# Will this change to a Trainium2 kernel pass its check?

The kernel runs 3 model parts in a row (gemma, jetmoe, whisper) on the 8 cores of one Trainium2 chip. It is written with Tile and Bass and kept as a source tree under src/, which a build step joins into one file. The check builds it, runs it in the instruction-level simulator with the race detector on, and compares the outputs with a reference. The source before the change passes.

## The change

~~~diff
--- a/src/common/plan.py
+++ b/src/common/plan.py
@@ -17,8 +17,7 @@
 JETMOE = {
     "ring": (0, 90112),
     "hs_all": (90112, 11264),
-    "s_ahead": (106496, 512),
-    "mine2": (105472, 1024),
+    "mine1": (105472, 1024),
     "mine0": (159744, 1536),
     "xT": (110592, 16384),
     "recv": (126976, 8192),
@@ -50,9 +49,9 @@
     "w_gate_piped": (0, 2, 4), "w_up_piped": (1, 3, 5),
     "y2": (6, 5), "row_z": (0, 0, 0, 1), "sum_z": (7, 2, 7, 0),
 }
-DOWN_BANKS = ((0, 3), (3, 3), (6, 3), (9, 3), (12, 2), (14, 2))
+DOWN_BANKS = ((0, 3), (3, 3), (6, 3), (9, 1), (10, 3), (13, 3))
 CUT_BANKS = ({"vector": 0, "scalar": 1}, {"vector": 2, "scalar": 3}, {"vector": 4, "scalar": 5})
-AHEAD_BANKS = (((6, 0, 6, None),), ((7, 0, 2, None), (6, 2, 2, 0)), ((7, 0, 6, 1),))
+AHEAD_BANKS = ((6, "vector"), (7, "scalar"))
 WHISPER_BANKS = {
     "columns": 0, "qkv_rows": 1, "qkv_gb": (5, 7), "x_own": 6,
     "qk": 6, "v": 7, "qk_turned": 5, "qkc_turned": 7,
@@ -67,9 +66,9 @@
 KV_BANKS_BESIDE_SCORES = [6, 7]
 check_apart([JETMOE[r] for r in ("ws", "early", "late")], [GEMMA[r] for r in ("hid0", "h2", "wo")])
 check_apart([WHISPER["x"], *WHISPER_LOADED], DENSE.values())
-check_apart([JETMOE[r] for r in ("mine0", "mine2")], [*DENSE.values(), *(WHISPER[r] for r in WHISPER)])
-check_apart([JETMOE[r] for r in ("x", "ws", "rows", "keep", "s_ahead", "recv", "early", "hs_all")], DENSE.values())
+check_apart([JETMOE[r] for r in ("mine0", "mine1")], [*DENSE.values(), *(WHISPER[r] for r in WHISPER)])
+check_apart([JETMOE[r] for r in ("x", "ws", "rows", "keep", "recv", "early", "hs_all")], DENSE.values())
 check_apart([JETMOE["x"]], [WHISPER[r] for r in WHISPER])
-check_apart([JETMOE[r] for r in ("x", "ws", "rows", "keep", "s_ahead", "recv", "early")], WHISPER_EARLY.values())
+check_apart([JETMOE[r] for r in ("x", "ws", "rows", "keep", "recv", "early")], WHISPER_EARLY.values())
 assert GEMMA_Y == JETMOE["x"]
 
--- a/src/jetmoe/ahead.py
+++ b/src/jetmoe/ahead.py
@@ -1,7 +1,7 @@
-from src.common.base import ALU, I32, N_CORES, P, ts
+from src.common.base import ALU, BF16, I32, N_CORES, P, ts
 from src.common.evacuate import copy
-from src.common.matmul import accumulate
-from src.jetmoe.config import DSL, E, FIRST, NEXT_D, PARTS, REST, UA
+from src.common.matmul import accumulate, turn
+from src.jetmoe.config import AHEAD, DSL, E, FIRST, GROUPS, NEXT_D, REST, UA
 def make_spread(k):
     pool, at = k.nc.gpsimd, k.space.used["early"]
     index = k.tile("early", "row_index", [E + 1, P], I32)
@@ -33,6 +33,14 @@
         k.nc.vector.scalar_tensor_tensor(
             k.weigh_ahead[:, u, :], ps[:, 0, :], 16.0 * u, k.gate_of[:], ALU.is_equal, ALU.mult
         )
+def turn_rest(k, bank):
+    first, n = GROUPS[-1]
+    def products():
+        ps = k.bank(bank(), [AHEAD, n, P], BF16)
+        blocks = [k.ahead_cut[:, first + a, :] for a in range(n)]
+        k.last = turn(k.nc, [ps[:, a, :] for a in range(n)], blocks, k.const.ident)
+        return lambda: copy(k.nc, "scalar", k.ahead_send[1][:].rearrange("p (n c) -> p n c", c=P), ps[:])
+    return products
 def send_ahead(k, i):
     return k.ex.scatter(
         k.ahead_recv[i][:], k.ahead_send[i][:], "R (u r) (S f) -> S (R r) u f", sizes=dict(u=UA), announce=False
--- a/src/jetmoe/config.py
+++ b/src/jetmoe/config.py
@@ -29,20 +29,18 @@
 RING = 11
 UP_START = 10
 BLOCKS_BEFORE = 11
-GROUPS = ((0, 6), (6, 6), (12, 4))
+GROUPS = ((0, 6), (6, 4), (10, 6))
 N_GROUPS = len(GROUPS)
-PARTS = ((0, 6, 0), (6, 4, 1), (10, 6, 2))
 DOWN = (
-    [(r, 2, 0, 16) for r in range(0, 16, 2)]
-    + [(16, 3, 0, 6), (19, 3, 0, 6)]
-    + [(16, 3, 6, 6), (19, 3, 6, 6)]
-    + [(16, 3, 12, 4), (19, 2, 12, 4), (21, 1, 12, 4)]
+    [(r, 2, 0, 16) for r in range(0, 12, 2)]
+    + [(r, min(3, NF - r), 0, 10) for r in range(12, NF, 3)]
+    + [(12, 5, 10, 6), (17, 5, 10, 6)]
 )
 SPENT_FROM = len(DOWN) - RING
 RING_PARTS = (0, 2, 6, RING, 2 * N_PIECES + len(DOWN))
 BESIDE = dict(dmas=4, flight=6)
-COMPLETE = (9, 11, 14)
-SEND_BEHIND = COMPLETE[1]
+COMPLETE = (9, 9, 11)
+CUT_TIME = (8, 10)
 FSJ = FSL // 16
 DSL = D // N_CORES
 def group_columns(g):
--- a/src/jetmoe/down.py
+++ b/src/jetmoe/down.py
@@ -4,7 +4,7 @@
 from src.common.matmul import multiply_used, turn
 from src.common.plan import AHEAD_BANKS, CUT_BANKS, DOWN_BANKS
 from src.jetmoe.config import (
-    AHEAD, COMPLETE, DOWN, GROUPS, N_GROUPS, N_PIECES, NEXT_D, NF, PARTS, PER_BANK, SEND_BEHIND, SPENT_FROM, WIN,
+    AHEAD, COMPLETE, CUT_TIME, DOWN, GROUPS, N_GROUPS, N_PIECES, NF, PER_BANK, SPENT_FROM, WIN,
 )
 from src.jetmoe.plan import bank_view, block_place
 def down_place(blk):
@@ -20,19 +20,22 @@
     groups = [GROUPS[g] for g in range(N_GROUPS) if COMPLETE[g] == n]
     spans = [range(first - col, first - col + count) for first, count in groups] or [range(cols)]
     return [(a, c) for span in spans for a in range(rows) for c in span]
-def down_pieces(k, p, pieces):
+def down_pieces(k, p, pieces, between=()):
+    between, count = dict(between), 0
     seen = 0
     for n in pieces:
         row, _, col, cols = DOWN[n]
         piece = k.ring.take(k.nc.tensor, 2 * N_PIECES + n)
         order = down_order(n)
-        ends = {sum(GROUPS[g]) - 1: p.full[g] for g in range(N_GROUPS) if COMPLETE[g] == n}
+        ends = {sum(GROUPS[g]) - 1: p.full[g] for g in range(N_GROUPS - 1) if COMPLETE[g] == n}
         for a, c in order:
             fb, blk = row + a, col + c
             need = max(down_place(blk)[0], fb // PER_BANK) + 1
             if n <= COMPLETE[0] and need > seen:
                 k.nc.tensor.wait_ge(p.upped, need)
                 seen = need
+            between.pop(count, lambda: None)()
+            count += 1
             mm = down_matmul(k, piece[:, ts(a * cols + c, P)], fb, blk)
             sems = [ends[blk]] if fb == NF - 1 and blk in ends else []
             done = [p.spent] if n >= SPENT_FROM else [p.spent, k.ring.freed]
@@ -40,26 +43,20 @@
 def cut_ahead(k, p, g, name):
     nc, b = k.nc, CUT_BANKS[g][name]
     at, n = DOWN_BANKS[b]
-    getattr(nc, name).wait_ge(p.full[g], 1)
+    getattr(nc, name).wait_ge(*((p.spent, len(DOWN)) if g == N_GROUPS - 1 else (p.full[g], 1)))
     copy(nc, name, k.ahead_cut[:, at : at + n, :], bank_view(k.ps[b], n, width=AHEAD)).then_inc(p.ahead_cut, 1)
-def turn_ahead(k, p, i):
-    nc, (first, n, g) = k.nc, PARTS[i]
+def turn_ahead(k, p, g):
+    nc, (first, n) = k.nc, GROUPS[g]
     nc.tensor.wait_ge(p.ahead_cut, sum(len(CUT_BANKS[h]) for h in range(g + 1)))
-    for b, at, count, before in AHEAD_BANKS[i]:
-        if before is not None:
-            nc.tensor.wait_ge(p.ahead, ahead_banks(before))
-        rows = k.ps[b][0:AHEAD, :].bitcast(BF16)
-        blocks = [k.ahead_cut[:, first + at + a, :] for a in range(count)]
-        turn(nc, [rows[:, ts(a, P)] for a in range(count)], blocks, k.const.ident, raises=(p, [p.ahead_turned]))
-def ahead_banks(i):
-    return sum(len(banks) for banks in AHEAD_BANKS[: i + 1])
-def copy_ahead(k, p, i, n, name):
-    nc, (first, _, _) = k.nc, PARTS[i]
-    b, at, count, _ = AHEAD_BANKS[i][n]
-    getattr(nc, name).wait_ge(p.ahead_turned, ahead_banks(i - 1) + n + 1)
-    column = (first + at) * P
-    dst = k.ahead_send[0][:, column : column + count * P] if column < NEXT_D else k.ahead_send[1][:]
-    copy(nc, name, dst, k.ps[b][0:AHEAD, :].bitcast(BF16)[:, 0 : count * P]).then_inc(p.ahead, 1)
+    rows = k.ps[AHEAD_BANKS[g][0]][0:AHEAD, :].bitcast(BF16)
+    blocks = [k.ahead_cut[:, first + a, :] for a in range(n)]
+    turn(nc, [rows[:, ts(a, P)] for a in range(n)], blocks, k.const.ident, raises=(p, [p.ahead_turned]))
+def copy_ahead(k, p, g, name):
+    nc, (first, n), (b, engine) = k.nc, GROUPS[g], AHEAD_BANKS[g]
+    if name == engine:
+        getattr(nc, name).wait_ge(p.ahead_turned, g + 1)
+        dst = k.ahead_send[0][:, first * P : (first + n) * P]
+        copy(nc, name, dst, k.ps[b][0:AHEAD, :].bitcast(BF16)[:, 0 : n * P]).then_inc(p.ahead, 1)
 def cut_windows(k, p, g, name):
     nc, b = k.nc, CUT_BANKS[g][name]
     at, n = DOWN_BANKS[b]
@@ -68,34 +65,25 @@
         dst = k.yw[:, at : at + n, :, c, :]
         last = copy(nc, name, dst, src)
     last.then_inc(p.cut[g], 1)
-def cut_group(k, p, g, name, urgent=(), later=()):
-    cut_ahead(k, p, g, name)
-    for i, n in urgent:
-        copy_ahead(k, p, i, n, name)
-    cut_windows(k, p, g, name)
-    for i, n in later:
-        copy_ahead(k, p, i, n, name)
 def cut_done(k, p):
     done = {(p.cut[g], len(CUT_BANKS[g])): [k.ps[b] for b in CUT_BANKS[g].values()] for g in range(N_GROUPS)}
-    done[p.cut[N_GROUPS - 1], len(CUT_BANKS[N_GROUPS - 1])] += [k.yw, k.hid, k.const.ident]
-    done[p.ahead, ahead_banks(1)] = [k.ahead_send[0], k.ps[6]]
-    done[p.ahead, ahead_banks(2)] = [k.ahead_send[1], k.ahead_cut, k.ps[7]]
+    done[p.cut[N_GROUPS - 1], len(CUT_BANKS[N_GROUPS - 1])] += [k.yw, k.ahead_cut, k.hid, k.const.ident]
+    done[p.ahead, len(AHEAD_BANKS)] = [k.ahead_send[0], *(k.ps[b] for b, _ in AHEAD_BANKS)]
     for n in range(SPENT_FROM, len(DOWN)):
         done[p.spent, n + 1] = k.ring.holding(2 * N_PIECES + n, 2 * N_PIECES + n)
     return done
 def down_section(k, p):
     with k.sections.timed("down", cut_done(k, p)):
-        down_pieces(k, p, range(0, COMPLETE[0] + 2))
-        turn_ahead(k, p, 0)
-        down_pieces(k, p, range(COMPLETE[0] + 2, COMPLETE[1] + 2))
-        turn_ahead(k, p, 1)
-        down_pieces(k, p, range(COMPLETE[1] + 2, len(DOWN)))
-        turn_ahead(k, p, 2)
-        cut_group(k, p, 0, "vector")
-        cut_group(k, p, 1, "vector", urgent=[(1, 0)])
-        cut_group(k, p, 2, "vector")
-        cut_group(k, p, 0, "scalar", later=[(0, 0)])
-        cut_group(k, p, 1, "scalar", urgent=[(1, 1)])
-        cut_group(k, p, 2, "scalar", later=[(2, 0)])
-        k.nc.gpsimd.wait_ge(p.spent, SEND_BEHIND)
+        down_pieces(k, p, range(0, COMPLETE[0] + 1))
+        turns = {at: lambda g=g: turn_ahead(k, p, g) for g, at in enumerate(CUT_TIME)}
+        down_pieces(k, p, range(COMPLETE[0] + 1, len(DOWN)), turns)
+        for name in ("vector", "scalar"):
+            for g in (0, 1):
+                cut_ahead(k, p, g, name)
+            for g in (0, 1):
+                copy_ahead(k, p, g, name)
+            for g in (0, 1):
+                cut_windows(k, p, g, name)
+            cut_ahead(k, p, 2, name)
+            cut_windows(k, p, 2, name)
 
--- a/src/jetmoe/fallback.py
+++ b/src/jetmoe/fallback.py
@@ -5,7 +5,7 @@
 from src.common.constants import select
 from src.common.evacuate import scaled
 from src.common.exchange import gather_over_cores, sum_over_cores
-from src.common.matmul import accumulate, turn
+from src.common.matmul import turn
 from src.common.norms import rsqrt_by_root, square_sum
 from src.common.plan import DENSE
 from src.jetmoe.config import (
@@ -37,6 +37,7 @@
     nc.tensor.matmul(place[:], k.over[:], k.const.ones[0:n, 0:1], start=True, stop=True)
     k.flag = k.tile("keep", "flag", [1, 1], I32)
     nc.vector.tensor_copy(k.flag[:], place[:])
+    k.overflows = nc.values_load(k.flag[:], min_val=0, max_val=(N_CORES + 2) * E)
 class Scratch:
     def __init__(self, k):
         tile = Space(k.program.arena, "dense", DENSE, {}).tile
@@ -81,25 +82,31 @@
     dve.memset(s.eps[:], EPS)
     rsqrt_by_root(nc, s.rstd[:], s.std[:], s.ssq[:], 1.0 / D, s.eps[:])
     dve.tensor_scalar(s.h[:], s.x[:], s.rstd[:], None, ALU.mult)
-    for j in range(ND):
-        turned = s.ps[j % 2][:].bitcast(BF16)[:, 0:P]
-        turn(nc, [turned], [s.h[:].rearrange("p (q j) -> p j q", j=ND)[:, j, :]], k.const.ident)
-        scaled(nc, "vector", s.hT[:, j, :], turned, k.gT[:, j : j + 1])
+    with k.tc.For_i(0, ND, 1) as j:
+        turned, one = s.ps[0][:].bitcast(BF16)[:, 0:P], bass.ds(j, 1)
+        block = s.h[:].rearrange("p (q j) -> p j q", j=ND)[:, one, :].rearrange("p o q -> p (o q)")
+        turn(nc, [turned], [block], k.const.ident)
+        scaled(nc, "vector", s.hT[:, one, :].rearrange("p o t -> p (o t)"), turned, k.gT[:, one])
+def add_product(k, ps, lhsT, rhs):
+    k.nc.tensor.matmul(ps, lhsT, rhs, start=False, stop=True, skip_group_check=True)
+def row_of(ap, n):
+    return ap[:, bass.ds(n, 1), :].rearrange("p o c -> p (o c)")
 def project(k, s):
-    nc, n = k.nc, 2
+    nc, n, weights = k.nc, 2, []
+    places = {(m, i): s.ps[2 + 2 * m + i][:, 0:P] for m in range(2) for i in range(n)}
     with k.tc.For_i(0, NF // n, 1) as f:
         for m, name in enumerate(("w_gate", "w_up")):
             v = k.ins[name][:, :, :].rearrange("o (p j) f -> p (o j) f", p=P)
-            w = s.w[:, ts(m, ND * n * P)].rearrange("p (j f) -> p j f", j=ND)
-            k.stream.aside(nc.gpsimd, [(w, v[:, :, bass.ds(f * (n * P), n * P)])])
-            for i in range(n):
-                ps = s.ps[2 + 2 * m + i][:, 0:P]
-                accumulate(nc, ps, [(w[:, j, ts(i, P)], s.hT[:, j, :]) for j in range(ND)])
-                if m == 0:
-                    nc.scalar.activation(s.act[:, ts(i, P)], ps, ACTF.Silu)
-                else:
-                    hid = s.hid[:, bass.ds(f * n + i, 1), :].rearrange("p f t -> p (f t)")
-                    nc.vector.tensor_tensor(hid, ps, s.act[:, ts(i, P)], ALU.mult)
+            weights.append(s.w[:, ts(m, ND * n * P)].rearrange("p (j f) -> p j f", j=ND))
+            k.stream.aside(nc.gpsimd, [(weights[m], v[:, :, bass.ds(f * (n * P), n * P)])])
+        for ps in places.values():
+            nc.vector.memset(ps, 0.0)
+        with k.tc.For_i(0, ND, 1) as j:
+            for (m, i), ps in places.items():
+                add_product(k, ps, row_of(weights[m], j)[:, ts(i, P)], row_of(s.hT[:], j))
+        for i in range(n):
+            nc.scalar.activation(s.act[:, ts(i, P)], places[0, i], ACTF.Silu)
+            nc.vector.tensor_tensor(row_of(s.hid[:], f * n + i), places[1, i], s.act[:, ts(i, P)], ALU.mult)
 def project_down(k, s, part, tokens):
     nc, n = k.nc, 512
     with k.tc.For_i(0, D // n, 1) as c:
@@ -108,7 +115,9 @@
         w = s.w[:].rearrange("p (f d) -> p f d", f=NF)
         k.stream.aside(nc.gpsimd, [(w, v[:, :, cols])])
         ps = s.ps[6][:]
-        accumulate(nc, ps, [(s.hid[:, f, :], w[:, f, :]) for f in range(NF)])
+        nc.vector.memset(ps, 0.0)
+        with k.tc.For_i(0, NF, 1) as f:
+            add_product(k, ps, row_of(s.hid[:], f), row_of(w, f))
         nc.vector.tensor_scalar(s.rows[:], ps, s.weight[:], None, ALU.mult)
         k.stream.aside(nc.gpsimd, [(part[tokens, cols], s.rows[:])])
 def add_shared(k, s, part, rank, move):
--- a/src/jetmoe/order.py
+++ b/src/jetmoe/order.py
@@ -6,7 +6,8 @@
 from src.common.plan import JETMOE
 from src.common.program import Layer
 from src.jetmoe.ahead import (
-    collect_ahead, fill_table, make_spread, send_ahead, send_shared, sum_ahead, turned_pairs, weigh_ahead,
+    collect_ahead, fill_table, make_spread, send_ahead, send_shared, sum_ahead, turn_rest,
+    turned_pairs, weigh_ahead,
 )
 from src.jetmoe.combine import collect, send_rows, store, sum_rows, turn_rows
 from src.jetmoe.config import BLOCKS_BEFORE, D, E, N_GROUPS, ND, OWN, TB
@@ -113,10 +114,8 @@
     k.tc.mark_branch_hint_location("overflow", "LikelyTaken")
     k.ahead_sent = [send_ahead(k, 0)]
     k.ex.settle()
-    return k.nc.gpsimd.nop()
 def fallback(k):
-    flag = k.nc.values_load(k.flag[:], min_val=0, max_val=(N_CORES + 2) * E)
-    with k.tc.If(flag > 0, preferred_fallthrough_block=True, label="overflow"):
+    with k.tc.If(k.overflows > 0, preferred_fallthrough_block=True, label="overflow"):
         recompute_dense(k)
 def handed(k, m, tokens):
     return turned_pairs(k, m, tokens)
@@ -127,6 +126,7 @@
 def others(k, background, bank):
     steps, rows = {}, {}
     def send_rest():
+        background.settle()
         k.ahead_sent.append(send_ahead(k, 1))
     def send(g):
         background.settle()
@@ -144,6 +144,7 @@
     for g in range(N_GROUPS):
         steps[f"turn{g}"] = lambda g=g: background.play(turn_rows(k, g, bank))
         steps[f"send{g}"], steps[f"add{g}"] = (lambda g=g: send(g)), (lambda g=g: add(g))
+    steps["turn_rest"] = lambda: background.play([turn_rest(k, bank)])
     steps.update(send_rest=send_rest, send_shared=send_shared_rows, add_ahead=add_ahead, done=k.ex.settle)
     return dict(steps, open_root=lambda: open_root(k))
 def collections(k):
--- a/src/jetmoe/plan.py
+++ b/src/jetmoe/plan.py
@@ -6,7 +6,7 @@
     AHEAD, CAP, D, DSL, E, FIRST, FSJ, FSL, group_width, N_BANKS, N_GROUPS, ND, NEXT_D, NF, OWN, PIECE, REST, RING,
     STRIDE, T, TB, UA,
 )
-MINE1 = 16384
+MINE2 = 16384
 AHEAD_AT = 1920
 KEEP_JUNK = 16384
 RECV_AT = 18368
@@ -40,11 +40,12 @@
     k.ahead_out = k.tile("keep", "ahead_out", [P, DSL], at=WEIGH_AT + 2 * UA * P + 2 * DSL)
     lay("hs_all", hs_all=[P, FSJ, T])
     k.yw = k.tile("hs_all", "yw", [P, ND, 2, N_CORES, 16], at=0)
-    lay("s_ahead", s_ahead=[P, DSL])
+    k.s_ahead = k.tile("keep", "s_ahead", [P, DSL], at=WEIGH_AT + 2 * UA * P + 4 * DSL)
+    k.pair = k.tile("keep", "pair", [2 * OWN, OWN], at=WEIGH_AT + 2 * UA * P + 6 * DSL)
     k.y_recv = [k.tile("recv", f"y_recv{g}", [P, 2, group_width(g)]) for g in groups]
     k.mine = [
         k.tile(region, f"mine{g}", [OWN, group_width(g)], at=at)
-        for g, (region, at) in enumerate((("mine0", 0), ("x", MINE1), ("mine2", 0)))
+        for g, (region, at) in enumerate((("mine0", 0), ("mine1", 0), ("x", MINE2)))
     ]
     k.ps = [k.bank(i, [P, 512]) for i in range(N_BANKS)]
     k.pipe = Pipeline(k)
@@ -58,7 +59,7 @@
         alloc = k.tc.alloc_semaphore
         for name in ("blocks", "gated", "upped", "filled", "taken", "ahead_cut", "ahead_turned"):
             setattr(self, name, alloc(name))
-        self.full = [alloc(f"full{g}") for g in range(N_GROUPS)]
+        self.full = [alloc(f"full{g}") for g in range(N_GROUPS - 1)]
         steps = k.sections.listed("step", 6 + N_GROUPS)
         self.started, self.tile3, self.summed, self.sent, self.spent, self.ahead, *self.cut = steps
 
--- a/src/jetmoe/route.py
+++ b/src/jetmoe/route.py
@@ -7,7 +7,7 @@
     return columns.rearrange("p (b i) -> p i b", b=OTHERS)
 def make_constants(k):
     pool = k.nc.gpsimd
-    k.space.lay(k, "early", lower=[P, P], before=[P, E + 1], pair=[2 * OWN, OWN])
+    k.space.lay(k, "early", lower=[P, P], before=[P, E + 1])
     less_than(pool, k.lower[:], 1)
     less_than(pool, k.before[:, 0:E], ROWS)
     pool.memset(k.before[:, E : E + 1], 1.0)
--- a/src/schedule.py
+++ b/src/schedule.py
@@ -49,8 +49,7 @@
 def jetmoe_to_whisper(j, w):
     whisper.load(w)
     w.others = jetmoe.others(j, w.background, w.next_bank)
-    left = jetmoe.send_first(j)
-    whisper.beside_sends(w, left)
+    jetmoe.send_first(j)
     jetmoe.fallback(j)
     whisper.open_exchange(w)
     whisper.take_input(w, j.ex, partial(jetmoe.handed, j), lambda: jetmoe.announce_ahead(j))
--- a/src/whisper/loads.py
+++ b/src/whisper/loads.py
@@ -35,13 +35,10 @@
     w_cq = whole(k.w_cq, runs(ins["w_cq"], NK))
     k.stream.load("whisper_x", [*first, *w_qkv])
     k.stream.load("whisper_rows", rest)
-    k.k_loads = [mem[0], *halves(k.w_ck, wck)]
-    k.next_loads = [mem[1], mem[2], *w_o, mem[3], w_cq, mem[4], mem[5]]
+    k.k_loads = [mem[0], *halves(k.w_ck, wck), mem[1], *w_o, mem[2], mem[3], w_cq, mem[4], mem[5]]
     k.v_loads = halves(k.w_cv, wcv)
 def load_k(k, after):
-    k.stream.load("whisper_k", k.k_loads, after=after)
-def load_next(k, after):
-    k.stream.load("whisper_next", k.next_loads, after=after, flight=IN_FLIGHT)
+    k.stream.load("whisper_k", k.k_loads, after=after, flight=IN_FLIGHT)
 def load_late(k, after):
     ins = k.ins
     k.space.lay(k, "late", w_up=[P, NK, UP], w_down=(NM, [P, D]))
--- a/src/whisper/order.py
+++ b/src/whisper/order.py
@@ -13,7 +13,7 @@
 from src.whisper.cross_query import (
     cross_q, cross_q_products, cross_q_tiles, cross_qc_tile, fold_cq, spread_cq, swap_cq,
 )
-from src.whisper.loads import load_input, load_k, load_last, load_late, load_next, own_gain
+from src.whisper.loads import load_input, load_k, load_last, load_late, own_gain
 from src.whisper.mlp import exchange_partials, final_residual, fold_up, gather_output, mlp, reduce_columns
 from src.whisper.plan import input_tiles, remote_tiles
 from src.whisper.project import co_projection, input_columns, o_projection, residual
@@ -42,75 +42,70 @@
     constants(k)
     k.remote = remote_tiles(k)
     k.background = Background(k, kv_units(k), conflicts)
-def beside_sends(k, left):
-    for g in range(3):
-        k.others[f"turn{g}"]()
-    k.background.settle()
-    load_k(k, left)
 def open_exchange(k):
     k.ex = Exchange(k.net, [tile[:] for tile in k.remote], sends=19, lanes=1, stream="whisper", tally=True)
 def take_input(k, exchange, summands, announce):
+    warm = partial(keep_warm, k)
     k.nc.scalar.preload_act_table_set("natural_log_exp_and_others")
     x = input_columns(k, exchange, summands, announce)
     run(x, 1)
     k.lnA, out = feature_columns(k, k.rowsA, k.early_tile, "lnA", "columns")
     out()
+    warm(2, 1)
     run(x)
-    k.others["send_shared"]()
-    k.others["send0"]()
     for i in range(3):
         fold_qkv(k, i)
     k.fold_qkv.split()
-    k.background.run("T00 T01 k_bias K00a K01a")
-    spread_qkv(k)
-    k.background.run("K00b K01b")
+    warm(2, 1)
 def self_attention(k):
     run, warm, others = k.background.run, partial(keep_warm, k), k.others
     project_qkv(k, 0)
     project_qkv(k, 1)
-    load_next(k, k.mark["x"])
+    load_k(k, k.mark["x"])
+    spread_qkv(k)
     more_constants(k)
     evacuate_qk(k)
     swap_c(k)
-    others["send1"]()
     project_qkv(k, 2)
-    run("T10")
+    others["turn0"]()
     self_transposes(k)
-    run("T11")
+    others["turn1"]()
     self_scores(k, 0)
     self_scores(k, 1)
     evacuate_v(k)
-    run("T20 K10 K11 T21")
+    others["turn2"]()
+    run("T00 T01 k_bias K00 K01")
     self_softmax(k, 0)
     self_softmax(k, 1)
     self_mix_transpose(k, (0, 1))
-    run("M0")
+    run("T10 T11")
     self_mix(k, (0, 1))
     gather_mixO(k)
-    run("K20")
+    run("T20 K10")
     self_transposes_c(k)
-    run("K21")
+    run("K11 T21")
     self_scores(k, 2)
     self_softmax(k, 2)
-    run("T30 T31")
+    run("M0 K20")
     self_mix_transpose(k, (2,))
-    warm(1, 4)
+    run("K21")
     self_mix(k, (2,))
     gather_mixC(k)
+    others["turn_rest"]()
     others["open_root"]()
-    others["send_rest"]()
-    others["send2"]()
+    others["send_shared"]()
+    others["send0"]()
 def self_output(k):
     run, others = k.background.run, k.others
     row_tables(k)
     late_constants(k)
-    run("own T40 K30 K31 T41 T50 K40 K41 T51")
+    run("own T30 T31 T40 K30 K31 T41")
     k.background.settle()
     k.res1 = residual(k, k.xb, 4, 0, "res1")
-    o_projection(k, lambda: run("M2"), lambda: run("norms"))
-    run("K50 K51 M4 v_bias")
+    o_projection(k, lambda: run("K40"), lambda: run("norms"))
+    others["send1"]()
+    run("T50 K41 M2 T51 v_bias K50 K51 M4")
     fold_cq(k)
-    others["add_ahead"]()
 def value(k, f):
     k.background.run("V%d0 V%d1" % (f, f))
     k.background.settle()
@@ -120,8 +115,9 @@
     bg.settle()
     swap_k(k, 0, 4)
     swap_k(k, 4, 6)
+    others["send_rest"]()
+    others["send2"]()
     others["done"]()
-    drip(k, 1)
     cross_q_products(k)
     load_late(k, k.mark["cq"])
     spread_cq(k)
@@ -136,23 +132,21 @@
     cross_scores(k, 0)
     cross_qc_tile(k)
     cross_softmax(k, 0)
-    others["add1"]()
-    others["add2"]()
     run("V10 V11")
     bg.settle()
     swap_v(k, 0, 2)
-    drip(k, 2)
     cross_scores(k, 1)
     value(k, 2)
-    drip(k, 2)
     cross_softmax(k, 1)
     k.nc.scalar.preload_act_table_set("gelu_apprx_tanh_and_others")
     value(k, 3)
-    drip(k, 2)
+    others["add1"]()
     value(k, 4)
-    drip(k, 1)
+    others["add_ahead"]()
     cross_norm(k, 0)
+    others["add2"]()
     value(k, 5)
+    drip(k, 4)
 def cross_mixing(k):
     for g in range(2):
         for j in range(2):
@@ -165,14 +159,13 @@
     cross_mix(k, [(0, 5), (1, 5)], last=True)
     cross_out(k)
     gather_cmix(k)
-    drip(k, 1)
+    drip(k, 6)
 def cross_output(k, stores):
     warm = partial(keep_warm, k)
     warm(6, 6)
     fold_up(k, (0, 1, 2))
     co_projection(k, lambda: warm(2, 3))
     fold_up(k, (3, 4))
-    drip(k, 1)
     assert not k.drips
     load_last(k, k.mark["x2s"])
     k.background.loads += stores()
~~~

## Review

The change rewrites the piece order, bank map and semaphore counts of the down section. This look is to show how src/jetmoe/down.py pairs waits and increments before the change, and what each of cut_ahead, turn_ahead and copy_ahead touches.

~~~text
$ cat -n src/jetmoe/down.py | sed -n '1,80p'
1	import concourse.bass as bass
2	from src.common.base import BF16, N_CORES, P, ts
3	from src.common.evacuate import copy
4	from src.common.matmul import multiply_used, turn
5	from src.common.plan import AHEAD_BANKS, CUT_BANKS, DOWN_BANKS
6	from src.jetmoe.config import (
7	    AHEAD, COMPLETE, DOWN, GROUPS, N_GROUPS, N_PIECES, NEXT_D, NF, PARTS, PER_BANK, SEND_BEHIND, SPENT_FROM, WIN,
8	)
9	from src.jetmoe.plan import bank_view, block_place
10	def down_place(blk):
11	    return next((b, blk - first) for b, (first, n) in enumerate(DOWN_BANKS) if first <= blk < first + n)
12	def down_matmul(k, w, fb, blk):
13	    b, slot = down_place(blk)
14	    return multiply_used(
15	        k.nc, block_place(k.ps[b], slot), w, k.hid[:, fb, :], k.shape_reg, whole=fb == 0,
16	        start=fb == 0 and slot == 0, stop=fb == NF - 1,
17	    )
18	def down_order(n):
19	    _, rows, col, cols = DOWN[n]
20	    groups = [GROUPS[g] for g in range(N_GROUPS) if COMPLETE[g] == n]
21	    spans = [range(first - col, first - col + count) for first, count in groups] or [range(cols)]
22	    return [(a, c) for span in spans for a in range(rows) for c in span]
23	def down_pieces(k, p, pieces):
24	    seen = 0
25	    for n in pieces:
26	        row, _, col, cols = DOWN[n]
27	        piece = k.ring.take(k.nc.tensor, 2 * N_PIECES + n)
28	        order = down_order(n)
29	        ends = {sum(GROUPS[g]) - 1: p.full[g] for g in range(N_GROUPS) if COMPLETE[g] == n}
30	        for a, c in order:
31	            fb, blk = row + a, col + c
32	            need = max(down_place(blk)[0], fb // PER_BANK) + 1
33	            if n <= COMPLETE[0] and need > seen:
34	                k.nc.tensor.wait_ge(p.upped, need)
35	                seen = need
36	            mm = down_matmul(k, piece[:, ts(a * cols + c, P)], fb, blk)
37	            sems = [ends[blk]] if fb == NF - 1 and blk in ends else []
38	            done = [p.spent] if n >= SPENT_FROM else [p.spent, k.ring.freed]
39	            p.signal(mm, *(sems + done * ((a, c) == order[-1])))
40	def cut_ahead(k, p, g, name):
41	    nc, b = k.nc, CUT_BANKS[g][name]
42	    at, n = DOWN_BANKS[b]
43	    getattr(nc, name).wait_ge(p.full[g], 1)
44	    copy(nc, name, k.ahead_cut[:, at : at + n, :], bank_view(k.ps[b], n, width=AHEAD)).then_inc(p.ahead_cut, 1)
45	def turn_ahead(k, p, i):
46	    nc, (first, n, g) = k.nc, PARTS[i]
47	    nc.tensor.wait_ge(p.ahead_cut, sum(len(CUT_BANKS[h]) for h in range(g + 1)))
48	    for b, at, count, before in AHEAD_BANKS[i]:
49	        if before is not None:
50	            nc.tensor.wait_ge(p.ahead, ahead_banks(before))
51	        rows = k.ps[b][0:AHEAD, :].bitcast(BF16)
52	        blocks = [k.ahead_cut[:, first + at + a, :] for a in range(count)]
53	        turn(nc, [rows[:, ts(a, P)] for a in range(count)], blocks, k.const.ident, raises=(p, [p.ahead_turned]))
54	def ahead_banks(i):
55	    return sum(len(banks) for banks in AHEAD_BANKS[: i + 1])
56	def copy_ahead(k, p, i, n, name):
57	    nc, (first, _, _) = k.nc, PARTS[i]
58	    b, at, count, _ = AHEAD_BANKS[i][n]
59	    getattr(nc, name).wait_ge(p.ahead_turned, ahead_banks(i - 1) + n + 1)
60	    column = (first + at) * P
61	    dst = k.ahead_send[0][:, column : column + count * P] if column < NEXT_D else k.ahead_send[1][:]
62	    copy(nc, name, dst, k.ps[b][0:AHEAD, :].bitcast(BF16)[:, 0 : count * P]).then_inc(p.ahead, 1)
63	def cut_windows(k, p, g, name):
64	    nc, b = k.nc, CUT_BANKS[g][name]
65	    at, n = DOWN_BANKS[b]
66	    for c in range(N_CORES):
67	        src = bank_view(k.ps[b], n)[:, :, bass.ds(k.start_of[c], WIN)].rearrange("p a (u r) -> p a u r", u=2)
68	        dst = k.yw[:, at : at + n, :, c, :]
69	        last = copy(nc, name, dst, src)
70	    last.then_inc(p.cut[g], 1)
71	def cut_group(k, p, g, name, urgent=(), later=()):
72	    cut_ahead(k, p, g, name)
73	    for i, n in urgent:
74	        copy_ahead(k, p, i, n, name)
75	    cut_windows(k, p, g, name)
76	    for i, n in later:
77	        copy_ahead(k, p, i, n, name)
78	def cut_done(k, p):
79	    done = {(p.cut[g], len(CUT_BANKS[g])): [k.ps[b] for b in CUT_BANKS[g].values()] for g in range(N_GROUPS)}
80	    done[p.cut[N_GROUPS - 1], len(CUT_BANKS[N_GROUPS - 1])] += [k.yw, k.hid, k.const.ident]
~~~

In src/jetmoe/down.py the old turn_ahead waits on the shared counter ahead_cut at line 47, raised by cut_ahead at line 44 on whichever engine name is given. The change lets each engine run cut_ahead for groups 0 and 1 back to back. The lines of src/jetmoe/down.py showed the pairings of waits but no values for N_PIECES, PER_BANK or AHEAD. What constants and piece lists does src/jetmoe/config.py hold?

~~~text
$ cat -n src/jetmoe/config.py | sed -n '1,70p'
1	from src.common.base import cut, EIGHT, N_CORES, P
2	T = 512
3	TB = T // P
4	D = 2048
5	NEXT_D = 1280
6	ND = D // P
7	E = 8
8	F = 2816
9	NF = F // P
10	FS = 1408
11	FSL = FS // N_CORES
12	FSA, FSB = P, FSL - P
13	EPS = 1e-5
14	FIRST, REST = NEXT_D // N_CORES, (D - NEXT_D) // N_CORES
15	AHEAD = 64
16	UA = AHEAD // 16
17	OTHERS = TB - 1
18	ROWS = P // N_CORES
19	OWN = OTHERS * ROWS
20	CAP = 168
21	WIN = 32
22	STRIDE = 170
23	PER_BANK = 3
24	N_BANKS = 8
25	UNIT = 2048
26	PIECE = 2 * UNIT
27	N_PIECES = ND * F // PIECE
28	BLOCKS_PER_PIECE = PIECE // P
29	RING = 11
30	UP_START = 10
31	BLOCKS_BEFORE = 11
32	GROUPS = ((0, 6), (6, 6), (12, 4))
33	N_GROUPS = len(GROUPS)
34	PARTS = ((0, 6, 0), (6, 4, 1), (10, 6, 2))
35	DOWN = (
36	    [(r, 2, 0, 16) for r in range(0, 16, 2)]
37	    + [(16, 3, 0, 6), (19, 3, 0, 6)]
38	    + [(16, 3, 6, 6), (19, 3, 6, 6)]
39	    + [(16, 3, 12, 4), (19, 2, 12, 4), (21, 1, 12, 4)]
40	)
41	SPENT_FROM = len(DOWN) - RING
42	RING_PARTS = (0, 2, 6, RING, 2 * N_PIECES + len(DOWN))
43	BESIDE = dict(dmas=4, flight=6)
44	COMPLETE = (9, 11, 14)
45	SEND_BEHIND = COMPLETE[1]
46	FSJ = FSL // 16
47	DSL = D // N_CORES
48	def group_columns(g):
49	    first, n = GROUPS[g]
50	    return slice(first * P, (first + n) * P)
51	def group_width(g):
52	    return GROUPS[g][1] * P
53	def input_shard_spec():
54	    return {
55	        **cut("w_gate w_up w_down", EIGHT, None, None),
56	        **cut("w_sg w_su w_sd", None, EIGHT),
57	    }
~~~

The printed down.py does not say where ahead_cut, ahead_send, yw and hid lie. How does src/jetmoe/plan.py place them, at which offsets of keep do the neighbours of the new s_ahead and pair lie, and which kind of semaphore is each counter?

~~~text
$ cat -n src/jetmoe/plan.py | sed -n '1,80p'
1	from functools import partial
2	from src.common.base import F32, N_CORES, P
3	from src.common.sections import Signals
4	from src.common.stream import Ring
5	from src.jetmoe.config import (
6	    AHEAD, CAP, D, DSL, E, FIRST, FSJ, FSL, group_width, N_BANKS, N_GROUPS, ND, NEXT_D, NF, OWN, PIECE, REST, RING,
7	    STRIDE, T, TB, UA,
8	)
9	MINE1 = 16384
10	AHEAD_AT = 1920
11	KEEP_JUNK = 16384
12	RECV_AT = 18368
13	WEIGH_AT = 20832
14	def place_tiles(k):
15	    lay, groups = partial(k.space.lay, k), range(N_GROUPS)
16	    lay("xT", xT=[P, ND, T])
17	    lay("ws", ws=[P, 2, ND, FSL])
18	    k.free("xT", "ws")
19	    lay("x", F32, sg=[P, NF, CAP])
20	    k.free("x")
21	    lay("x", y=[P, TB, D])
22	    lay("xT", hid=[P, NF, CAP])
23	    k.y_send = [k.tile("ws", f"y_send{g}", [P, 2, group_width(g)]) for g in groups]
24	    lay("rows", hT=[P, ND, CAP], hsT=[P, 2, T], hs_last=[P, FSL])
25	    lay("keep", wsd=[P, FSJ, DSL])
26	    lay("keep", F32, sg_s=[P, FSL], sg_last=[P, FSL])
27	    lay("keep", hs=(2, [P, FSL]), s_send=[P, TB, DSL], sx=[P, D])
28	    k.junk = k.tile("keep", "junk", [P, D], at=KEEP_JUNK)
29	    lay("early", gates=[P, TB, E])
30	    k.ring = Ring(k.tc, [k.tile("ring", f"ring{i}", [P, PIECE]) for i in range(RING)])
31	    at = AHEAD_AT
32	    k.ahead_cut = k.tile("rows", "ahead_cut", [P, ND, AHEAD], at=at)
33	    at += 2 * ND * AHEAD
34	    k.ahead_send = [k.tile("rows", "ahead0", [AHEAD, NEXT_D], at=at)]
35	    k.ahead_send += [k.tile("rows", "ahead1", [AHEAD, D - NEXT_D], at=at + 2 * NEXT_D)]
36	    k.ahead_recv = [k.tile("keep", "ahead_recv0", [P, UA, FIRST], at=RECV_AT)]
37	    k.ahead_recv += [k.tile("keep", "ahead_recv1", [P, UA, REST], at=RECV_AT + 2 * UA * FIRST)]
38	    k.weigh_ahead = k.tile("keep", "weigh_ahead", [P, UA, P], at=WEIGH_AT)
39	    k.x_ahead = k.tile("keep", "x_ahead", [P, DSL], at=WEIGH_AT + 2 * UA * P)
40	    k.ahead_out = k.tile("keep", "ahead_out", [P, DSL], at=WEIGH_AT + 2 * UA * P + 2 * DSL)
41	    lay("hs_all", hs_all=[P, FSJ, T])
42	    k.yw = k.tile("hs_all", "yw", [P, ND, 2, N_CORES, 16], at=0)
43	    lay("s_ahead", s_ahead=[P, DSL])
44	    k.y_recv = [k.tile("recv", f"y_recv{g}", [P, 2, group_width(g)]) for g in groups]
45	    k.mine = [
46	        k.tile(region, f"mine{g}", [OWN, group_width(g)], at=at)
47	        for g, (region, at) in enumerate((("mine0", 0), ("x", MINE1), ("mine2", 0)))
48	    ]
49	    k.ps = [k.bank(i, [P, 512]) for i in range(N_BANKS)]
50	    k.pipe = Pipeline(k)
51	def block_place(bank, slot):
52	    return bank[:, slot * STRIDE : slot * STRIDE + CAP]
53	def bank_view(bank, n, at=0, width=CAP):
54	    return bank[:, 0 : n * STRIDE].rearrange("p (a s) -> p a s", s=STRIDE)[:, :, at : at + width]
55	class Pipeline(Signals):
56	    def __init__(self, k):
57	        super().__init__()
58	        alloc = k.tc.alloc_semaphore
59	        for name in ("blocks", "gated", "upped", "filled", "taken", "ahead_cut", "ahead_turned"):
60	            setattr(self, name, alloc(name))
61	        self.full = [alloc(f"full{g}") for g in range(N_GROUPS)]
62	        steps = k.sections.listed("step", 6 + N_GROUPS)
63	        self.started, self.tile3, self.summed, self.sent, self.spent, self.ahead, *self.cut = steps
~~~

The region table that the change edits was printed as a fragment. What are the full region tables of src/common/plan.py, and which regions of JETMOE, GEMMA, DENSE and WHISPER share bytes with keep, mine1, x and early?

~~~text
$ cat -n src/common/plan.py | sed -n '1,76p'
1	from src.common.arena import check_apart
2	CONST = (210688, 1568)
3	GEMMA = {
4	    "h2": (0, 18432),
5	    "hid0": (18432, 18432),
6	    "hid1": (36864, 18432),
7	    "hid2": (55296, 18432),
8	    "hid3": (73728, 18432),
9	    "wo": (92160, 9216),
10	    "wr": (101376, 9216),
11	    "w0": (110592, 24576),
12	    "w1": (135168, 24576),
13	    "w2": (159744, 24576),
14	    "keep": (184320, 26368),
15	}
16	GEMMA_Y = (162176, 18432)
17	JETMOE = {
18	    "ring": (0, 90112),
19	    "hs_all": (90112, 11264),
20	    "s_ahead": (106496, 512),
21	    "mine2": (105472, 1024),
22	    "mine0": (159744, 1536),
23	    "xT": (110592, 16384),
24	    "recv": (126976, 8192),
25	    "rows": (135168, 8064),
26	    "ws": (143232, 11264),
27	    "early": (154496, 5248),
28	    "x": (162176, 18432),
29	    "late": (180608, 3712),
30	    "keep": (184320, 23808),
31	}
32	DENSE = {"w": (0, 24576), "hid": (110592, 11264), "x": (65728, 16384)}
33	WHISPER_LOADED = [(32768, 32960), (86208, 3904)]
34	WHISPER = {
35	    "remote": (0, 32768),
36	    "first": (32768, 57344),
37	    "memT": (90112, 15360),
38	    "late": (106496, 28672),
39	    "wide": (143232, 15744),
40	    "work": (180608, 22080),
41	    "x": (208128, 2560),
42	    "gain": (212256, 32),
43	}
44	WHISPER_EARLY = {"early": (110592, 16384)}
45	GEMMA_BANKS = {
46	    "xT": (0, 1, 6), "rot": 7, "k": 2, "v": 3, "q": (4, 5),
47	    "scores": 6, "turned": 1, "mix": 7,
48	    "gain": (2, 3), "y": (2, 3), "row_y": 1, "row_x": 1, "sum_y": 0, "sum_x": 6, "x1T": 0, "r2": 6,
49	    "w_gate": (4, 2), "w_up": (5, 3),
50	    "w_gate_piped": (0, 2, 4), "w_up_piped": (1, 3, 5),
51	    "y2": (6, 5), "row_z": (0, 0, 0, 1), "sum_z": (7, 2, 7, 0),
52	}
53	DOWN_BANKS = ((0, 3), (3, 3), (6, 3), (9, 3), (12, 2), (14, 2))
54	CUT_BANKS = ({"vector": 0, "scalar": 1}, {"vector": 2, "scalar": 3}, {"vector": 4, "scalar": 5})
55	AHEAD_BANKS = (((6, 0, 6, None),), ((7, 0, 2, None), (6, 2, 2, 0)), ((7, 0, 6, 1),))
56	WHISPER_BANKS = {
57	    "columns": 0, "qkv_rows": 1, "qkv_gb": (5, 7), "x_own": 6,
58	    "qk": 6, "v": 7, "qk_turned": 5, "qkc_turned": 7,
59	    "self_scores": (6, 5, 7), "self_P": 6, "self_mix": 5,
60	    "project": (5, 6), "gram": 7,
61	    "memT": (0, 1),
62	    "cq_rows": 0, "cq_gb": 5, "cq": 7, "cq_turned": 7, "cqc": 5,
63	    "scores": (0, 3), "P": (0, 1, 3, 4), "norm": 0, "mix": 2, "mix_c": 5,
64	    "up_gb": 4, "x2_turned": 7, "up": (0, 1, 2, 3, 4), "ln3": 6, "down": (7, 5, 0), "reduce": 4,
65	}
66	KV_BANKS = [2, 3, 4]
67	KV_BANKS_BESIDE_SCORES = [6, 7]
68	check_apart([JETMOE[r] for r in ("ws", "early", "late")], [GEMMA[r] for r in ("hid0", "h2", "wo")])
69	check_apart([WHISPER["x"], *WHISPER_LOADED], DENSE.values())
70	check_apart([JETMOE[r] for r in ("mine0", "mine2")], [*DENSE.values(), *(WHISPER[r] for r in WHISPER)])
71	check_apart([JETMOE[r] for r in ("x", "ws", "rows", "keep", "s_ahead", "recv", "early", "hs_all")], DENSE.values())
72	check_apart([JETMOE["x"]], [WHISPER[r] for r in WHISPER])
73	check_apart([JETMOE[r] for r in ("x", "ws", "rows", "keep", "s_ahead", "recv", "early")], WHISPER_EARLY.values())
74	assert GEMMA_Y == JETMOE["x"]
~~~

The printed lines and the change place s_ahead at keep offset 20832+1024+1024=22880 (512 bytes) and pair at 20832+1024+1536=23392 (96 bytes), inside the 23808 bytes of keep, and WHISPER work ends at 202688, which is keep offset 18368. The listed steps spent, ahead and cut come from sections.listed in plan.py line 62. How does src/common/sections.py enter a timed section, and what does Signals.signal raise?

~~~text
$ cat -n src/common/sections.py | sed -n '1,80p'
1	class Sections:
2	    def __init__(self, tc):
3	        self.tc, self.held = tc, {}
4	    def listed(self, kind, n):
5	        held = self.held.setdefault(kind, [])
6	        while len(held) < n:
7	            held.append(self.tc.alloc_semaphore(f"{kind}{len(held)}"))
8	        return held[:n]
9	    def counted(self, name, kind, n):
10	        return Section(self.tc, name, self.listed(kind, n))
11	    def timed(self, name, done):
12	        return self.tc.tile_critical(name=name, done={at: [tile[:] for tile in tiles] for at, tiles in done.items()})
13	class Signals:
14	    def __init__(self):
15	        self.owed = []
16	    def signal(self, instruction, *sems):
17	        queue = [*self.owed, *sems]
18	        if queue:
19	            instruction.then_inc(queue[0], 1)
20	        self.owed = queue[1:]
21	class Section:
22	    def __init__(self, tc, name, sems):
23	        self.tc, self.name, self.sems, self.done = tc, name, sems, {}
24	        self.count = [0] * len(sems)
25	    def __enter__(self):
26	        self.guard = self.tc.tile_critical(name=self.name, done=self.done)
27	        self.marker = self.guard.__enter__()
28	        return self
29	    def __exit__(self, *error):
30	        return self.guard.__exit__(*error)
31	    def mark(self, instruction, n, tiles=(), by=1):
32	        instruction.then_inc(self.sems[n], by)
33	        self.count[n] += by
34	        at = self.sems[n], self.count[n]
35	        self.done.setdefault(at, []).extend(tile[:] for tile in tiles)
36	        return at
37	    def wait(self, engine, *marks):
38	        for sem, value in marks:
39	            engine.wait_ge(sem, value)
~~~

In sections.py, signal defers owed raises to the next instruction, so full1 comes before spent of piece 9. The counter ahead_cut stays suspect: vector and scalar can each raise it for groups 0 and 1, with nothing that orders the group 1 raises behind the wait at 2. Do other passing sections in src wait for a partial count of a counter that two engines raise, such as upped or gated?

~~~text
$ grep -rnE 'wait_ge|then_inc|\.signal\(|raises=|\.mark\(|alloc_semaphore|counted\(' src
src/jetmoe/dispatch.py:56:            done.then_inc(signal, 1)
src/jetmoe/down.py:34:                k.nc.tensor.wait_ge(p.upped, need)
src/jetmoe/down.py:39:            p.signal(mm, *(sems + done * ((a, c) == order[-1])))
src/jetmoe/down.py:43:    getattr(nc, name).wait_ge(p.full[g], 1)
src/jetmoe/down.py:44:    copy(nc, name, k.ahead_cut[:, at : at + n, :], bank_view(k.ps[b], n, width=AHEAD)).then_inc(p.ahead_cut, 1)
src/jetmoe/down.py:47:    nc.tensor.wait_ge(p.ahead_cut, sum(len(CUT_BANKS[h]) for h in range(g + 1)))
src/jetmoe/down.py:50:            nc.tensor.wait_ge(p.ahead, ahead_banks(before))
src/jetmoe/down.py:53:        turn(nc, [rows[:, ts(a, P)] for a in range(count)], blocks, k.const.ident, raises=(p, [p.ahead_turned]))
src/jetmoe/down.py:59:    getattr(nc, name).wait_ge(p.ahead_turned, ahead_banks(i - 1) + n + 1)
src/jetmoe/down.py:62:    copy(nc, name, dst, k.ps[b][0:AHEAD, :].bitcast(BF16)[:, 0 : count * P]).then_inc(p.ahead, 1)
src/jetmoe/down.py:70:    last.then_inc(p.cut[g], 1)
src/jetmoe/down.py:100:        k.nc.gpsimd.wait_ge(p.spent, SEND_BEHIND)
src/jetmoe/shared.py:19:        act.then_inc(p.tile3, 1)
src/jetmoe/shared.py:20:        nc.vector.wait_ge(p.tile3, 1)
src/jetmoe/shared.py:26:        mult.then_inc(p.tile3, 1)
src/jetmoe/shared.py:33:        nc.tensor.wait_ge(p.tile3, 2)
src/jetmoe/shared.py:37:        last.then_inc(p.tile3, 1)
src/jetmoe/shared.py:38:        nc.scalar.wait_ge(p.tile3, 3)
src/jetmoe/shared.py:42:        last.then_inc(p.tile3, 1)
src/jetmoe/shared.py:53:    accumulate(k.nc, shared_down_place(k), pairs, start=False, raises=(p, [p.summed]), skip_group_check=True)
src/jetmoe/shared.py:57:        nc.scalar.wait_ge(p.summed, b + 1)
src/jetmoe/shared.py:60:            take.then_inc(p.taken, 1)
src/jetmoe/shared.py:61:            nc.scalar.wait_ge(p.taken, b + 1)
src/jetmoe/shared.py:63:        take.then_inc(p.sent, 1)
src/jetmoe/plan.py:58:        alloc = k.tc.alloc_semaphore
src/jetmoe/routed.py:28:    wait = k.nc.tensor.wait_ge
src/jetmoe/routed.py:37:    wait = k.nc.tensor.wait_ge
src/jetmoe/routed.py:45:            k.nc.tensor.wait_ge(p.sent, b)
src/jetmoe/routed.py:49:    p.up.run([(j, f) for f in range(NF)], {(j, NF - 1): lambda: k.nc.tensor.wait_ge(p.sent, TB)})
src/jetmoe/routed.py:55:        nc.scalar.wait_ge(p.filled, b + 1)
src/jetmoe/routed.py:56:        nc.scalar.activation(k.sg[:, PER_BANK * b : PER_BANK * b + n, :], bank_view(k.ps[b], n), ACTF.Silu).then_inc(
src/jetmoe/routed.py:64:        nc.vector.wait_ge(p.filled, N_BANKS + b + 1)
src/jetmoe/routed.py:65:        nc.vector.tensor_tensor(k.hid[:, sl, :], bank_view(k.ps[b], n), k.sg[:, sl, :], ALU.mult).then_inc(
src/whisper/mlp.py:91:    with k.sections.counted("partial_sums", "step", 3) as s:
src/whisper/mlp.py:96:            summed.append(s.mark(last, 0, [k.hid, k.w_down[-1], *dn] if b == 2 else ()))
src/whisper/mlp.py:100:            s.mark(copy(nc, engine, k.y3[:, lo:hi, :], dn[b][:]), n, [k.y3, dn[b]])
src/gemma/mlp.py:31:    with k.sections.counted(f"gate_up{n}", "step", 3) as s:
src/gemma/mlp.py:36:            multiplied.append(s.mark(last, pe, read if multiplied else ()))
src/gemma/mlp.py:39:        s.wait(nc.scalar, s.mark(scaled_gate, dve, [ps["w_gate"]]))
src/gemma/mlp.py:41:        activated = s.mark(activation, act, [gate])
(61 lines in all)
~~~

The grep shows then_inc calls at lines 56 and 65 of src/jetmoe/routed.py, but cuts off the counters that line 56 and line 65 raise. In src/jetmoe/routed.py, which engines raise gated and upped?

~~~text
$ cat -n src/jetmoe/routed.py | sed -n '1,80p'
1	from src.common.base import ACTF, ALU
2	from src.common.matmul import multiply_used
3	from src.common.stream import Reader
4	from src.jetmoe.config import BLOCKS_BEFORE, BLOCKS_PER_PIECE, N_BANKS, N_PIECES, ND, NF, PER_BANK, TB, UP_START
5	from src.jetmoe.dispatch import evacuate_gathered
6	from src.jetmoe.plan import bank_view, block_place
7	from src.jetmoe.shared import shared_activate, shared_down_products, shared_turn, take_shared_rows
8	class Projection:
9	    def __init__(self, k, p, phase):
10	        self.k, self.p, self.phase = k, p, phase
11	        self.weights = Reader(k.ring, k.nc.tensor, p, phase * N_PIECES, N_PIECES, BLOCKS_PER_PIECE)
12	    def run(self, order, before=()):
13	        k, p, before = self.k, self.p, dict(before)
14	        for j, f in order:
15	            w = self.weights.block(j * NF + f)
16	            before.pop((j, f), lambda: None)()
17	            b, slot = divmod(f, PER_BANK)
18	            mm = multiply_used(
19	                k.nc, block_place(k.ps[b], slot), w, k.hT[:, j, :], k.shape_reg, whole=j == 0,
20	                start=j == 0 and slot == 0, stop=j == ND - 1,
21	            )
22	            sems = [p.started] if (self.phase, j, f) == (1, 0, 0) else []
23	            if j == ND - 1 and (slot == PER_BANK - 1 or f == NF - 1):
24	                sems.append(p.filled)
25	            self.weights.used(j * NF + f, mm, *sems)
26	        assert not before
27	def gate_projection(k, p):
28	    wait = k.nc.tensor.wait_ge
29	    cuts = (0, 4 * PER_BANK, 6 * PER_BANK, NF)
30	    order = [(j, f) for lo, hi in zip(cuts, cuts[1:]) for j in range(2) for f in range(lo, hi)]
31	    order += [(j, f) for j in range(2, ND) for f in range(NF)]
32	    def finish_shared():
33	        shared_turn(k, TB - 1, k.hs_last, p)
34	        wait(p.blocks, ND - 1 - BLOCKS_BEFORE)
35	    Projection(k, p, 0).run(order, {(0, cuts[1]): finish_shared, (0, cuts[2]): lambda: wait(p.tile3, 4)})
36	def up_projection_start(k, p):
37	    wait = k.nc.tensor.wait_ge
38	    freed_by_act = {(0, PER_BANK * b): lambda b=b: wait(p.gated, b + 1) for b in range(N_BANKS)}
39	    p.up.run([(j, f) for j in range(UP_START) for f in range(NF)], freed_by_act)
40	def up_projection_rest(k, p):
41	    for b in range(TB):
42	        j = UP_START + b
43	        p.up.run([(j, f) for f in range(NF - 1)])
44	        if b:
45	            k.nc.tensor.wait_ge(p.sent, b)
46	        p.up.run([(j, NF - 1)])
47	        shared_down_products(k, p, b)
48	    j = UP_START + TB
49	    p.up.run([(j, f) for f in range(NF)], {(j, NF - 1): lambda: k.nc.tensor.wait_ge(p.sent, TB)})
50	    p.up.run([(j, f) for j in range(UP_START + TB + 1, ND) for f in range(NF)])
51	def activate_gate(k, p):
52	    nc = k.nc
53	    for b in range(N_BANKS):
54	        n = min(PER_BANK, NF - PER_BANK * b)
55	        nc.scalar.wait_ge(p.filled, b + 1)
56	        nc.scalar.activation(k.sg[:, PER_BANK * b : PER_BANK * b + n, :], bank_view(k.ps[b], n), ACTF.Silu).then_inc(
57	            p.gated, 1
58	        )
59	def multiply_up(k, p):
60	    nc = k.nc
61	    for b in range(N_BANKS):
62	        n = min(PER_BANK, NF - PER_BANK * b)
63	        sl = slice(PER_BANK * b, PER_BANK * b + n)
64	        nc.vector.wait_ge(p.filled, N_BANKS + b + 1)
65	        nc.vector.tensor_tensor(k.hid[:, sl, :], bank_view(k.ps[b], n), k.sg[:, sl, :], ALU.mult).then_inc(
66	            p.upped, 1
67	        )
68	def gate_section(k, p):
69	    used = [k.hsT, k.hs_last, k.sg_last, k.rstd, k.const.ident, *k.ring.slots, k.sg, k.hT, k.gT, k.slot_rstd, *k.ps]
70	    with k.sections.timed("gate", {(p.tile3, 4): used}):
71	        shared_activate(k, TB - 1, p)
72	        evacuate_gathered(k, range(BLOCKS_BEFORE, ND - 1), signal=p.blocks)
73	        gate_projection(k, p)
74	        activate_gate(k, p)
75	def up_start_section(k, p):
76	    slots = k.ring.holding(N_PIECES, N_PIECES + (UP_START * NF - 1) // BLOCKS_PER_PIECE)
77	    with k.sections.timed("up_start", {(p.started, 1): [*slots, k.hT, *k.ps]}):
78	        p.up = Projection(k, p, 1)
79	        up_projection_start(k, p)
80	def up_section(k, p):
~~~

In routed.py upped is raised by vector and gated by scalar alone, so each partial count there has one raiser, unlike ahead_cut. The next hazard is bytes: whisper wide (143232) over y_send. Which tiles does src/whisper/loads.py place there, and when are they loaded?

~~~text
$ cat -n src/whisper/loads.py | sed -n '1,70p'
1	import concourse.bass as bass
2	from src.common.base import P, ts
3	from src.common.stream import in_steps, row, runs, tiles_of, whole
4	from src.whisper.config import CW, D, IN_FLIGHT, LAST, LATE_IN_FLIGHT, NC, NF, NK, NM, UP
5	def vectors(k):
6	    k.space.lay(k, "first", rowsA=[2, D], b_qkv=[1, 3 * CW], b_ck=[1, 320])
7	    k.space.lay(k, "first", rowsB=[4, D], rowsO=[3, CW], b_cv=[1, 320], b_cq=[1, CW], b_up=[1, UP])
8	    def rows(tile, names):
9	        return [tile], [(tile[n : n + 1], row(k.ins[s][:])) for n, s in enumerate(names.split())]
10	    qkv = [k.b_qkv], [(k.b_qkv[:, ts(n, CW)], row(k.ins["b_" + s][:])) for n, s in enumerate("qkv")]
11	    first = [rows(k.rowsA, "g_a b_a"), qkv]
12	    rest = [rows(k.b_ck, "b_ck"), rows(k.rowsB, "g_c b_c g_m b_m"), rows(k.rowsO, "b_o b_co b_down")]
13	    return first, [*rest, rows(k.b_cv, "b_cv"), rows(k.b_cq, "b_cq"), rows(k.b_up, "b_up")]
14	def own_gain(k):
15	    k.own_g = k.tile("gain", "own_g", [CW // 2, 2])
16	    mine = k.ins["g_a"][bass.ds(k.program.rank("scalar") * CW, CW)]
17	    k.stream.aside(k.nc.scalar, [(k.own_g[:], mine.rearrange("(q m) -> q m", m=2))])
18	def load_input(k):
19	    ins = k.ins
20	    heads, own = (2, [P, 5, 320]), [P, NK, CW]
21	    first, rest = vectors(k)
22	    k.space.lay(k, "first", w_qkv=(3, own), w_ck=heads, mem=(NF, [P, D]), w_oO=[P, NC, CW], w_oC=[P, 2, CW])
23	    k.space.lay(k, "first", w_cq=own, w_cv=heads)
24	    k.space.lay(k, "wide", w_coO=[P, NC, CW], w_coC=[64, 4, CW])
25	    memr = tiles_of(ins["mem"])
26	    wck, wcv = runs(ins["w_ck"], NK), runs(ins["w_cv"], NK)
27	    wo = ins["w_o"][:, :].rearrange("(i r) c -> r i c", r=320)
28	    mem = [whole(k.mem[f], memr[:, f]) for f in range(NF)]
29	    def halves(tiles, src):
30	        return [whole(t, src[:, 5 * n : 5 * n + 5]) for n, t in enumerate(tiles)]
31	    w_qkv = [whole(w, runs(ins["w_" + s], NK)) for w, s in zip(k.w_qkv, "qkv")]
32	    mid = ins["w_o"][:, :].rearrange("(i r) c -> i r c", r=320)[:, 128:192].rearrange("i (s q) c -> i s (q c)", q=2)
33	    w_o = [([k.w_oO], [(k.w_oO[:, 0::2], wo[0:128]), (k.w_oO[:, 1::2], wo[192:320])])]
34	    w_o += [([k.w_oC], [(k.w_oC[:].rearrange("p q c -> p (q c)"), mid)])]
35	    w_cq = whole(k.w_cq, runs(ins["w_cq"], NK))
36	    k.stream.load("whisper_x", [*first, *w_qkv])
37	    k.stream.load("whisper_rows", rest)
38	    k.k_loads = [mem[0], *halves(k.w_ck, wck)]
39	    k.next_loads = [mem[1], mem[2], *w_o, mem[3], w_cq, mem[4], mem[5]]
40	    k.v_loads = halves(k.w_cv, wcv)
41	def load_k(k, after):
42	    k.stream.load("whisper_k", k.k_loads, after=after)
43	def load_next(k, after):
44	    k.stream.load("whisper_next", k.next_loads, after=after, flight=IN_FLIGHT)
45	def load_late(k, after):
46	    ins = k.ins
47	    k.space.lay(k, "late", w_up=[P, NK, UP], w_down=(NM, [P, D]))
48	    wco = ins["w_co"][:, :].rearrange("(i r) c -> r i c", r=320)
49	    wup = runs(ins["w_up"], NK)
50	    wdown = ins["w_down"][:, :].rearrange("(p m) c -> p m c", m=NM)
51	    wd = [whole(w, wdown[:, m]) for m, w in enumerate(k.w_down)]
52	    k.last_loads = wd[LAST:]
53	    loads = [
54	        *k.v_loads, ([k.w_coO], [(k.w_coO[:, 0::2], wco[0:128]), (k.w_coO[:, 1::2], wco[192:320])]), whole(k.w_coC, wco[128:192]),
55	        in_steps(k.w_up, wup, 2), *wd[:LAST],
56	    ]
57	    k.stream.load("whisper_late", loads, after=after, flight=LATE_IN_FLIGHT)
58	def load_last(k, after):
59	    k.stream.load("whisper_last", k.last_loads, after=after)
~~~

The w_coO bytes over y_send are loaded by load_late, behind the changed send2. Open is pair, now at 184320+23392=207712 inside GEMMA keep (184320, 26368). When does src/schedule.py start jetmoe.begin against gemma?

~~~text
$ cat -n src/schedule.py | sed -n '1,75p'
1	from functools import partial
2	from src.common.steps import run
3	from src.gemma import order as gemma
4	from src.jetmoe import order as jetmoe
5	from src.whisper import order as whisper
6	def run_layers(program):
7	    with program.tc.manual_schedule():
8	        g, j, w = gemma.Gemma(program), jetmoe.Jetmoe(program), whisper.Whisper(program)
9	        program.offsets(w)
10	        whisper.begin(w)
11	        gemma.attention(g)
12	        gemma.first_group(g)
13	        gemma_to_jetmoe(g, j, w)
14	        jetmoe.before_routed(j)
15	        jetmoe.routed(j)
16	        jetmoe_to_whisper(j, w)
17	        whisper.self_attention(w)
18	        whisper.self_output(w)
19	        whisper.cross_attention(w)
20	        whisper.cross_mixing(w)
21	        whisper.cross_output(w, stores=lambda: jetmoe.collected(j))
22	def gemma_to_jetmoe(g, j, w):
23	    mlp, tail = gemma.other_groups(g), gemma.output(g, first=jetmoe.D)
24	    run(mlp, 1)
25	    jetmoe.begin(j)
26	    run(mlp)
27	    jetmoe.route(j, 0)
28	    run(tail, 1)
29	    jetmoe.prefetch(j, after=g.hidden_sent)
30	    jetmoe.receive(j, gemma.handed(g))
31	    for t in range(3):
32	        run(tail, 1)
33	        if t == 0:
34	            jetmoe.load_routed(j, 1)
35	        else:
36	            jetmoe.route(j, t)
37	    run(tail, 1)
38	    jetmoe.tile_ahead(j, 0, between=lambda: run(tail, 1))
39	    jetmoe.tile_ahead(j, 1)
40	    run(tail, 1)
41	    jetmoe.load_routed(j, 2, after=g.last_sum)
42	    jetmoe.last_tiles(j)
43	    run(tail)
44	    jetmoe.connect(j, whisper.input_tiles(w))
45	    for t in range(4):
46	        gemma.store(g, t)
47	    jetmoe.load_shared_down(j)
48	    jetmoe.load_routed(j, 3)
49	def jetmoe_to_whisper(j, w):
50	    whisper.load(w)
51	    w.others = jetmoe.others(j, w.background, w.next_bank)
52	    left = jetmoe.send_first(j)
53	    whisper.beside_sends(w, left)
54	    jetmoe.fallback(j)
55	    whisper.open_exchange(w)
56	    whisper.take_input(w, j.ex, partial(jetmoe.handed, j), lambda: jetmoe.announce_ahead(j))
57	    w.drips += jetmoe.collections(j)
~~~

The offset of pair falls at byte 23392 of the gemma region keep, as their two regions begin at the same address 184320. Which gemma tiles are laid in keep and in what order, so that the live ones at bytes 23392 to 23488 can be found?

~~~text
$ grep -rnE '"keep"|keep_tile|keep=' src/gemma
src/gemma/norm.py:6:    gain = k.tile("keep", name, shape, F32)
src/gemma/order.py:116:    k.rows["z"] = k.tile("keep", "rows_z", [P, P], F32, at=XS_AT)
src/gemma/plan.py:19:    lay("keep", ga_raw=[P, KD], xs=[P, NT, COLS], gm_raw=[P, 2], gr_raw=[16, 2], junk=[P, COLS], x1=[P, NT, COLS])
src/gemma/plan.py:20:    lay("keep", F32, sx=[P, NT], sx_eps=[P, NT], ra=[P, NT], r2=[P, NT, P], diag=[P, P], gate=[P, 3, P])
src/gemma/plan.py:21:    lay("keep", F32, st=(2, [P, 8]), shares=(NT, [P, 8]), r=(NT, [P, 8]))
src/gemma/plan.py:22:    lay("keep", x1T=(NT, [P, 2, P]), x1rT=(NT, [16, 2, P]), gelu=(2, [P, 3, P]), up=(2, [P, 3, P]))
src/gemma/plan.py:23:    lay("keep", hid_mine=(5, [P, 3, P]))
src/gemma/plan.py:24:    k.row = {n: k.tile("keep", f"row_{n}", [P, P], F32) for n in "yx"}
src/gemma/plan.py:25:    k.rows = {n: k.tile("keep", f"rows_{n}", [P, P], F32) for n in "yx"}
src/gemma/attention.py:8:    pool, k.mask = k.nc.gpsimd, k.tile("keep", "mask", [P, 3, P])
~~~

schedule.py starts jetmoe.begin after one step of gemma's mlp and before the rest, while gemma keep is in use; rows_y and rows_x follow hid_mine. Which shapes do the gains and the mask have, and with what constants, and who calls them?

~~~text
$ grep -rnE 'gain\(|gain_|_gain|^(D|NT|KD|COLS|P|XS_AT|T|N_CORES)\b|^[A-Z, _]+ = |def .*gain|k\.mask\b|broadcast_gain|norm import' src/gemma
src/gemma/norm.py:5:def make_gain(k, name, raw, shape):
src/gemma/norm.py:9:def make_row_gain(k, name, i):
src/gemma/norm.py:12:    return make_gain(k, name, ps[:], [P, COLS])
src/gemma/norm.py:24:def weigh(k, t, n, y, gain, out):
src/gemma/config.py:2:T = 512
src/gemma/config.py:3:NT = 4
src/gemma/config.py:4:D = 2304
src/gemma/config.py:5:KD = 18
src/gemma/config.py:6:HD = 256
src/gemma/config.py:7:COLS = D // N_CORES
src/gemma/config.py:8:FF = 9216
src/gemma/config.py:9:FC = FF // N_CORES
src/gemma/config.py:10:NG = 3
src/gemma/config.py:11:EPS = 1e-6
src/gemma/config.py:12:ROOT_D = 1.0 / 48.0
src/gemma/config.py:13:CAP = 50.0
src/gemma/config.py:14:SCORE = 0.0625 / CAP
src/gemma/config.py:15:BIG = 3.0e38
src/gemma/mlp.py:4:from src.gemma.norm import add_residual, scale, weigh
src/gemma/mlp.py:49:ORDER = [(g, r, j) for g in range(NG) for r in range(N_CORES) for j in range(3)]
src/gemma/mlp.py:50:LAST_GROUP = (NG - 1) * N_CORES * 3
src/gemma/mlp.py:51:SHARE_BEHIND, FINISH_BEHIND = 8, 60
src/gemma/mlp.py:52:CUTS = ((LAST_GROUP,), (LAST_GROUP, LAST_GROUP + SHARE_BEHIND), (SHARE_BEHIND,), (SHARE_BEHIND, FINISH_BEHIND))
src/gemma/order.py:15:from src.gemma.norm import make_gain, make_row_gain, share
src/gemma/order.py:39:    k.ga = make_gain(k, "ga", k.ga_raw[:], [P, KD])
src/gemma/order.py:73:    k.g_a2, k.g_m2 = make_row_gain(k, "g_a2", 0), make_row_gain(k, "g_m2", 1)
src/gemma/order.py:74:    k.gm = make_gain(k, "gm", k.gm_raw[:], [P, 2])
src/gemma/order.py:75:    k.gr = make_gain(k, "gr", k.gr_raw[:], [16, 2])
src/gemma/plan.py:4:XS_AT = 64
src/gemma/attention.py:8:    pool, k.mask = k.nc.gpsimd, k.tile("keep", "mask", [P, 3, P])
src/gemma/attention.py:9:    beyond_diagonal(pool, k.mask[:, 0, :])
src/gemma/attention.py:10:    pool.memset(k.mask[:, 1, :], 0.0)
src/gemma/attention.py:11:    up_to_diagonal(pool, k.mask[:, 2, :])
src/gemma/attention.py:27:    mask = k.mask[:, 3 - len(keys) :, :].rearrange("p a b -> p (a b)")
src/gemma/oproj.py:6:from src.gemma.norm import add_residual, own_squares, scale, weigh
~~~

The gemma plan lays the tiles of keep at lines 19 to 25, and the constants decide the running end. In src/gemma/order.py, in which order are the gains and the mask laid?

~~~text
$ cat -n src/gemma/order.py | sed -n '28,107p'
28	    k.ex = Exchange(k.net, [tile[:] for tile in early], sends=24, lanes=6, stream="early")
29	    load_attention(k)
30	    load_first_group(k, "w_gate", None)
31	    k.const.make_ones()
32	    load_tables(k)
33	    load_columns(k)
34	    make_zeros(k, "w2")
35	    keep_warm(k, 9, 7)
36	    k.const.make_identity()
37	    make_mask(k)
38	    k.program.rank("gpsimd")
39	    k.ga = make_gain(k, "ga", k.ga_raw[:], [P, KD])
40	    k.const.make_identity32()
41	    transpose_x(k, 0, range(3), "vector")
42	    input_stats(k, 0)
43	    keep_warm(k, 4, 4)
44	    transpose_x(k, 1, (0, 1), "vector")
45	    transpose_x(k, 1, (2,), "scalar")
46	    input_stats(k, 1)
47	    input_scale(k, 0)
48	    project_k(k, 0)
49	    rot = [rotary_tables(k, u) for u in range(2)]
50	    run(rot[0], 1)
51	    keep_warm(k, 7, 4)
52	    project_v(k, 0)
53	    transpose_x(k, 2, (0, 1), "vector")
54	    transpose_x(k, 2, (2,), "scalar")
55	    run(rot[0])
56	    transpose_x(k, 3, (0, 1), "vector")
57	    transpose_x(k, 3, (2,), "scalar")
58	    input_stats(k, 2)
59	    input_stats(k, 3)
60	    rotate_k(k, 0)
61	    project_k(k, 1)
62	    input_scale(k, 1)
63	    project_v(k, 1)
64	    run(rot[1], 1)
65	    return rot[1]
66	def attention(k):
67	    attention_output(k, attend_tiles(k, prologue(k)))
68	def attend_tiles(k, rot1):
69	    q, a = ([stage(k, t) for t in range(NT)] for stage in (project_q, attend))
70	    play(q[0], rot1, (q[1], 1), (a[0], 1), q[1], (a[0], 1), (q[2], 1), (a[1], 1), a[0])
71	    rotate_k(k, 1)
72	    play(q[2], (a[1], 1), (q[3], 2), a[1], (a[2], 1), q[3], lambda: keep_warm(k, 4, 4), (a[2], 1), (a[3], 1), a[2])
73	    k.g_a2, k.g_m2 = make_row_gain(k, "g_a2", 0), make_row_gain(k, "g_m2", 1)
74	    k.gm = make_gain(k, "gm", k.gm_raw[:], [P, 2])
75	    k.gr = make_gain(k, "gr", k.gr_raw[:], [16, 2])
76	    keep_warm(k, 4, 4)
77	    return a[3]
78	def attention_output(k, last):
79	    o = [output_projection(k, t) for t in range(NT)]
80	    play((last, 1), (o[0], 1), last, o[0], (o[1], 1))
81	    share(k, 0, "y")
82	    load_first_group(k, "w_up", k.last_row)
83	    play(o[1], (o[2], 1))
84	    share(k, 1, "y")
85	    run(o[2])
86	    keep_warm(k, 5, 5)
87	    residual(k, 0)
88	    run(o[3], 1)
89	    share(k, 2, "y")
90	    mlp_input(k, 0)
91	    run(o[3])
92	    residual(k, 1)
93	    share(k, 3, "y")
94	    keep_warm(k, 6, 5)
95	    share(k, 0, "x")
96	    mlp_input(k, 1)
97	    load_gate_up(k, 1, k.last_x1T)
98	    keep_warm(k, 4, 5)
99	    residual(k, 2)
100	    share(k, 1, "x")
101	def first_group(k):
102	    k.free("hid0", "hid1", "hid2", "hid3")
103	    k.hid = {(t, g): k.tile(f"hid{t}", f"hid{t}{g}", [P, N_CORES, 3, P]) for t in range(NT) for g in range(NG)}
104	    s = [mlp_scale(k, t) for t in range(NT)]
105	    u = [gate_up(k, 0, t, t) for t in range(NT)]
106	    run(u[0], 1)
107	    share(k, 2, "x")
~~~

The gemma lines place mask at keep bytes 22880 to 23648, so the new s_ahead and pair lie in it; attention is traced before jetmoe.begin. The wait on ahead_cut at 2 has no line that closes it. Does the check report it?

## Verdict

1. The change completes groups 0 and 1 in the same piece: COMPLETE becomes (9, 9, 11), so full0 and full1 are both raised in piece 9, before turn_ahead(0) in piece 10. Vector and scalar each run cut_ahead(0), then cut_ahead(1).
2. Before, full1 was raised in piece 11, after the tensor engine's turn_ahead(0) behind piece 10. No group 1 cut could raise ahead_cut before the wait for 2.
3. Now vector waits for full0, cuts, waits for full1 and cuts, with no wait for scalar. Both cuts raise ahead_cut, so vector alone can bring it to 2 while scalar's cut of blocks 3 to 5 is unfinished. The tensor engine then transposes unordered blocks. This weighs most: likely a semaphore race. The detector's exact rule is not in the printed lines, so its report remains uncertain.
4. Memory: s_ahead (keep 22880) and pair (keep 23392) lie in gemma's mask, 22880 to 23648. attend_tiles is traced before jetmoe.begin. w_coO shares ws bytes with y_send, but load_late follows send2.
5. Counts: spent reaches 12 with piece 11; ahead reaches 2; ahead_cut is released at cut[2], though turn_rest later reads it.
6. Open: dynamic loops of fallback and the early values_load; these weigh less.

Forecast: semaphore race.

## The check

~~~text
tile_stack_gemma_jetmoe_whisper.py: 52 modules, 3336 lines
E   concourse.bass_interp.WorkerRaceCondition: Worker process crashed during simulation: 1 (exit code 1), 2 (exit code 1), 3 (exit code 1), 4 (exit code 1), 5 (exit code 1), 6 (exit code 1), 7 (exit code 1), 8 (exit code 1)
E   Worker 1 raised bass_rust.SemaphoreRace: PE (I-7106) waits for semaphore $196 ahead_cut >= 2, which can be met by Activation (I-7204) (incremented it to 1), DVE (I-7172) (incremented it to 2) and also by DVE (I-7172) (incremented it to 2), DVE (I-7174) (incremented it to 4): on hardware the wait may pass after either.
E   (The other workers' errors are in this exception's `raised`, and on stderr.)
1 failed
~~~

## Finding the cause

The run reported SemaphoreRace on ahead_cut: PE's wait for 2 can be met by Activation and DVE, or by two DVE increments, as step 3 of the verdict weighed. Do the changed lines of src/jetmoe/down.py show every increment and wait of this counter and the engines' order?

~~~text
$ cat -n src/jetmoe/down.py | sed -n '20,90p'
20	    groups = [GROUPS[g] for g in range(N_GROUPS) if COMPLETE[g] == n]
21	    spans = [range(first - col, first - col + count) for first, count in groups] or [range(cols)]
22	    return [(a, c) for span in spans for a in range(rows) for c in span]
23	def down_pieces(k, p, pieces, between=()):
24	    between, count = dict(between), 0
25	    seen = 0
26	    for n in pieces:
27	        row, _, col, cols = DOWN[n]
28	        piece = k.ring.take(k.nc.tensor, 2 * N_PIECES + n)
29	        order = down_order(n)
30	        ends = {sum(GROUPS[g]) - 1: p.full[g] for g in range(N_GROUPS - 1) if COMPLETE[g] == n}
31	        for a, c in order:
32	            fb, blk = row + a, col + c
33	            need = max(down_place(blk)[0], fb // PER_BANK) + 1
34	            if n <= COMPLETE[0] and need > seen:
35	                k.nc.tensor.wait_ge(p.upped, need)
36	                seen = need
37	            between.pop(count, lambda: None)()
38	            count += 1
39	            mm = down_matmul(k, piece[:, ts(a * cols + c, P)], fb, blk)
40	            sems = [ends[blk]] if fb == NF - 1 and blk in ends else []
41	            done = [p.spent] if n >= SPENT_FROM else [p.spent, k.ring.freed]
42	            p.signal(mm, *(sems + done * ((a, c) == order[-1])))
43	def cut_ahead(k, p, g, name):
44	    nc, b = k.nc, CUT_BANKS[g][name]
45	    at, n = DOWN_BANKS[b]
46	    getattr(nc, name).wait_ge(*((p.spent, len(DOWN)) if g == N_GROUPS - 1 else (p.full[g], 1)))
47	    copy(nc, name, k.ahead_cut[:, at : at + n, :], bank_view(k.ps[b], n, width=AHEAD)).then_inc(p.ahead_cut, 1)
48	def turn_ahead(k, p, g):
49	    nc, (first, n) = k.nc, GROUPS[g]
50	    nc.tensor.wait_ge(p.ahead_cut, sum(len(CUT_BANKS[h]) for h in range(g + 1)))
51	    rows = k.ps[AHEAD_BANKS[g][0]][0:AHEAD, :].bitcast(BF16)
52	    blocks = [k.ahead_cut[:, first + a, :] for a in range(n)]
53	    turn(nc, [rows[:, ts(a, P)] for a in range(n)], blocks, k.const.ident, raises=(p, [p.ahead_turned]))
54	def copy_ahead(k, p, g, name):
55	    nc, (first, n), (b, engine) = k.nc, GROUPS[g], AHEAD_BANKS[g]
56	    if name == engine:
57	        getattr(nc, name).wait_ge(p.ahead_turned, g + 1)
58	        dst = k.ahead_send[0][:, first * P : (first + n) * P]
59	        copy(nc, name, dst, k.ps[b][0:AHEAD, :].bitcast(BF16)[:, 0 : n * P]).then_inc(p.ahead, 1)
60	def cut_windows(k, p, g, name):
61	    nc, b = k.nc, CUT_BANKS[g][name]
62	    at, n = DOWN_BANKS[b]
63	    for c in range(N_CORES):
64	        src = bank_view(k.ps[b], n)[:, :, bass.ds(k.start_of[c], WIN)].rearrange("p a (u r) -> p a u r", u=2)
65	        dst = k.yw[:, at : at + n, :, c, :]
66	        last = copy(nc, name, dst, src)
67	    last.then_inc(p.cut[g], 1)
68	def cut_done(k, p):
69	    done = {(p.cut[g], len(CUT_BANKS[g])): [k.ps[b] for b in CUT_BANKS[g].values()] for g in range(N_GROUPS)}
70	    done[p.cut[N_GROUPS - 1], len(CUT_BANKS[N_GROUPS - 1])] += [k.yw, k.ahead_cut, k.hid, k.const.ident]
71	    done[p.ahead, len(AHEAD_BANKS)] = [k.ahead_send[0], *(k.ps[b] for b, _ in AHEAD_BANKS)]
72	    for n in range(SPENT_FROM, len(DOWN)):
73	        done[p.spent, n + 1] = k.ring.holding(2 * N_PIECES + n, 2 * N_PIECES + n)
74	    return done
75	def down_section(k, p):
76	    with k.sections.timed("down", cut_done(k, p)):
77	        down_pieces(k, p, range(0, COMPLETE[0] + 1))
78	        turns = {at: lambda g=g: turn_ahead(k, p, g) for g, at in enumerate(CUT_TIME)}
79	        down_pieces(k, p, range(COMPLETE[0] + 1, len(DOWN)), turns)
80	        for name in ("vector", "scalar"):
81	            for g in (0, 1):
82	                cut_ahead(k, p, g, name)
83	            for g in (0, 1):
84	                copy_ahead(k, p, g, name)
85	            for g in (0, 1):
86	                cut_windows(k, p, g, name)
87	            cut_ahead(k, p, 2, name)
88	            cut_windows(k, p, 2, name)
~~~

Each use of ahead_cut in the whole of src decides how the counter can be split by group. Which lines name it, in plan.py, down.py and elsewhere?

~~~text
$ grep -rnE 'ahead_cut|alloc\(' src
src/jetmoe/down.py:47:    copy(nc, name, k.ahead_cut[:, at : at + n, :], bank_view(k.ps[b], n, width=AHEAD)).then_inc(p.ahead_cut, 1)
src/jetmoe/down.py:50:    nc.tensor.wait_ge(p.ahead_cut, sum(len(CUT_BANKS[h]) for h in range(g + 1)))
src/jetmoe/down.py:52:    blocks = [k.ahead_cut[:, first + a, :] for a in range(n)]
src/jetmoe/down.py:70:    done[p.cut[N_GROUPS - 1], len(CUT_BANKS[N_GROUPS - 1])] += [k.yw, k.ahead_cut, k.hid, k.const.ident]
src/jetmoe/plan.py:32:    k.ahead_cut = k.tile("rows", "ahead_cut", [P, ND, AHEAD], at=at)
src/jetmoe/plan.py:60:        for name in ("blocks", "gated", "upped", "filled", "taken", "ahead_cut", "ahead_turned"):
src/jetmoe/plan.py:61:            setattr(self, name, alloc(name))
src/jetmoe/plan.py:62:        self.full = [alloc(f"full{g}") for g in range(N_GROUPS - 1)]
src/jetmoe/ahead.py:40:        blocks = [k.ahead_cut[:, first + a, :] for a in range(n)]
~~~

The printed message gave the error of worker 1 alone. Do the other workers in check.log report the same wait on ahead_cut, or another counter or access?

~~~text
$ grep -rnE 'SemaphoreRace:|RaceCondition:|PsumBankConflict|uninitialized|conflicting' check.log
31:bass_rust.SemaphoreRace: PE (I-7106) waits for semaphore $196 ahead_cut >= 2, which can be met by Activation (I-7204) (incremented it to 1), DVE (I-7172) (incremented it to 2) and also by DVE (I-7172) (incremented it to 2), DVE (I-7174) (incremented it to 4): on hardware the wait may pass after either.
45:bass_rust.SemaphoreRace: PE (I-7106) waits for semaphore $196 ahead_cut >= 2, which can be met by Activation (I-7204) (incremented it to 1), DVE (I-7172) (incremented it to 2) and also by DVE (I-7172) (incremented it to 2), DVE (I-7174) (incremented it to 4): on hardware the wait may pass after either.
59:bass_rust.SemaphoreRace: PE (I-7106) waits for semaphore $196 ahead_cut >= 2, which can be met by Activation (I-7204) (incremented it to 1), DVE (I-7172) (incremented it to 2) and also by DVE (I-7172) (incremented it to 2), DVE (I-7174) (incremented it to 4): on hardware the wait may pass after either.
73:bass_rust.SemaphoreRace: PE (I-7106) waits for semaphore $196 ahead_cut >= 2, which can be met by Activation (I-7204) (incremented it to 1), DVE (I-7172) (incremented it to 2) and also by DVE (I-7172) (incremented it to 2), DVE (I-7174) (incremented it to 4): on hardware the wait may pass after either.
87:bass_rust.SemaphoreRace: PE (I-7106) waits for semaphore $196 ahead_cut >= 2, which can be met by Activation (I-7204) (incremented it to 1), DVE (I-7172) (incremented it to 2) and also by DVE (I-7172) (incremented it to 2), DVE (I-7174) (incremented it to 4): on hardware the wait may pass after either.
101:bass_rust.SemaphoreRace: PE (I-7106) waits for semaphore $196 ahead_cut >= 2, which can be met by Activation (I-7204) (incremented it to 1), DVE (I-7172) (incremented it to 2) and also by DVE (I-7172) (incremented it to 2), DVE (I-7174) (incremented it to 4): on hardware the wait may pass after either.
115:bass_rust.SemaphoreRace: PE (I-7106) waits for semaphore $196 ahead_cut >= 2, which can be met by Activation (I-7204) (incremented it to 1), DVE (I-7172) (incremented it to 2) and also by DVE (I-7172) (incremented it to 2), DVE (I-7174) (incremented it to 4): on hardware the wait may pass after either.
129:bass_rust.SemaphoreRace: PE (I-7106) waits for semaphore $196 ahead_cut >= 2, which can be met by Activation (I-7204) (incremented it to 1), DVE (I-7172) (incremented it to 2) and also by DVE (I-7172) (incremented it to 2), DVE (I-7174) (incremented it to 4): on hardware the wait may pass after either.
143:E   concourse.bass_interp.WorkerRaceCondition: Worker process crashed during simulation: 1 (exit code 1), 2 (exit code 1), 3 (exit code 1), 4 (exit code 1), 5 (exit code 1), 6 (exit code 1), 7 (exit code 1), 8 (exit code 1)
[cut]
~~~

In src, down.py line 47 is the one place that raises the counter ahead_cut and line 50 the one that waits for it; all eight worker reports in check.log name that wait. Does a separate counter for each of the two turned groups remove the race?

The message names PE's wait for ahead_cut >= 2, which is turn_ahead(0) at src/jetmoe/down.py line 50. Line 47 raises one shared counter after each cut_ahead, on DVE and on Activation. The change gave groups 0 and 1 the same completing piece (COMPLETE = (9, 9, 11)) and put both cuts of each engine in one loop (lines 81 and 82), so full0 and full1 are both raised before PE reaches the wait in piece 10. DVE can then raise the counter twice, for groups 0 and 1, while Activation has not finished its half of group 0, blocks 3 to 5. Before the change full1 was raised in piece 11, behind turn_ahead(0). The run itself counted Activation 1, DVE 2, DVE 4.

~~~diff
--- a/src/jetmoe/down.py
+++ b/src/jetmoe/down.py
@@ -44,10 +44,12 @@
     nc, b = k.nc, CUT_BANKS[g][name]
     at, n = DOWN_BANKS[b]
     getattr(nc, name).wait_ge(*((p.spent, len(DOWN)) if g == N_GROUPS - 1 else (p.full[g], 1)))
-    copy(nc, name, k.ahead_cut[:, at : at + n, :], bank_view(k.ps[b], n, width=AHEAD)).then_inc(p.ahead_cut, 1)
+    cut = copy(nc, name, k.ahead_cut[:, at : at + n, :], bank_view(k.ps[b], n, width=AHEAD))
+    if g < N_GROUPS - 1:
+        cut.then_inc(p.ahead_cut[g], 1)
 def turn_ahead(k, p, g):
     nc, (first, n) = k.nc, GROUPS[g]
-    nc.tensor.wait_ge(p.ahead_cut, sum(len(CUT_BANKS[h]) for h in range(g + 1)))
+    nc.tensor.wait_ge(p.ahead_cut[g], len(CUT_BANKS[g]))
     rows = k.ps[AHEAD_BANKS[g][0]][0:AHEAD, :].bitcast(BF16)
     blocks = [k.ahead_cut[:, first + a, :] for a in range(n)]
     turn(nc, [rows[:, ts(a, P)] for a in range(n)], blocks, k.const.ident, raises=(p, [p.ahead_turned]))
--- a/src/jetmoe/plan.py
+++ b/src/jetmoe/plan.py
@@ -57,9 +57,10 @@
     def __init__(self, k):
         super().__init__()
         alloc = k.tc.alloc_semaphore
-        for name in ("blocks", "gated", "upped", "filled", "taken", "ahead_cut", "ahead_turned"):
+        for name in ("blocks", "gated", "upped", "filled", "taken", "ahead_turned"):
             setattr(self, name, alloc(name))
         self.full = [alloc(f"full{g}") for g in range(N_GROUPS - 1)]
+        self.ahead_cut = [alloc(f"ahead_cut{g}") for g in range(N_GROUPS - 1)]
         steps = k.sections.listed("step", 6 + N_GROUPS)
         self.started, self.tile3, self.summed, self.sent, self.spent, self.ahead, *self.cut = steps
 
~~~

Each of the two counters is raised once by DVE and once by Activation, and PE waits for the full count of 2, so the reported race should be gone. The kernel likely passes; a later fault in the moved whisper steps, hidden so far by this early stop, remains possible.

~~~text
tile_stack_gemma_jetmoe_whisper.py: 52 modules, 3339 lines
Relative error of output 0 in the simulator: 7.891e-03
Relative error of output 1 in the simulator: 8.938e-03
Relative error of output 2 in the simulator: 9.926e-03
1 passed
~~~

The fix was run again with one part left out at a time (lines of the changed kernel):
- src/jetmoe/down.py:47: needed; without it: E   TypeError: 'list' object is not an instance of 'SemaphoreHandle'
- src/jetmoe/down.py:50: needed; without it: E   TypeError: 'list' object is not an instance of 'SemaphoreHandle'
- src/jetmoe/plan.py:60: not needed, the check passes without it.
- src/jetmoe/plan.py:63: needed; without it: E   TypeError: 'bass_rust.SemaphoreHandle' object is not subscriptable

What is left of the fix, which passes:

~~~diff
--- a/src/jetmoe/down.py
+++ b/src/jetmoe/down.py
@@ -44,10 +44,12 @@
     nc, b = k.nc, CUT_BANKS[g][name]
     at, n = DOWN_BANKS[b]
     getattr(nc, name).wait_ge(*((p.spent, len(DOWN)) if g == N_GROUPS - 1 else (p.full[g], 1)))
-    copy(nc, name, k.ahead_cut[:, at : at + n, :], bank_view(k.ps[b], n, width=AHEAD)).then_inc(p.ahead_cut, 1)
+    cut = copy(nc, name, k.ahead_cut[:, at : at + n, :], bank_view(k.ps[b], n, width=AHEAD))
+    if g < N_GROUPS - 1:
+        cut.then_inc(p.ahead_cut[g], 1)
 def turn_ahead(k, p, g):
     nc, (first, n) = k.nc, GROUPS[g]
-    nc.tensor.wait_ge(p.ahead_cut, sum(len(CUT_BANKS[h]) for h in range(g + 1)))
+    nc.tensor.wait_ge(p.ahead_cut[g], len(CUT_BANKS[g]))
     rows = k.ps[AHEAD_BANKS[g][0]][0:AHEAD, :].bitcast(BF16)
     blocks = [k.ahead_cut[:, first + a, :] for a in range(n)]
     turn(nc, [rows[:, ts(a, P)] for a in range(n)], blocks, k.const.ident, raises=(p, [p.ahead_turned]))
--- a/src/jetmoe/plan.py
+++ b/src/jetmoe/plan.py
@@ -60,6 +60,7 @@
         for name in ("blocks", "gated", "upped", "filled", "taken", "ahead_cut", "ahead_turned"):
             setattr(self, name, alloc(name))
         self.full = [alloc(f"full{g}") for g in range(N_GROUPS - 1)]
+        self.ahead_cut = [alloc(f"ahead_cut{g}") for g in range(N_GROUPS - 1)]
         steps = k.sections.listed("step", 6 + N_GROUPS)
         self.started, self.tile3, self.summed, self.sent, self.spent, self.ahead, *self.cut = steps
 
~~~

## Why

COMPLETE in src/jetmoe/config.py makes groups 0 and 1 end in piece 9, so PE raises full0 and full1 ahead of turn_ahead(0) in piece 10. In src/jetmoe/down.py DVE and Activation each run cut_ahead for both groups, and each such cut raises the one semaphore ahead_cut. PE's wait for 2 could be met by one raise of each engine or by two of DVE; the failing run reported this SemaphoreRace on all eight workers. With one counter for each of the two turned groups the check passed; the same patch drops group 2's raise, which no run separates. In these runs the shared counter ahead_cut failed where group 1 raises could precede PE's wait for group 0, and held, in the source before the change, where full1 came behind that wait; separate counters held without that order.

Read before the verdict: src/jetmoe/down.py:1-80, src/jetmoe/config.py:1-70, src/jetmoe/plan.py:1-80, src/common/plan.py:1-76, src/common/sections.py:1-80, src/jetmoe/routed.py:1-80, src/whisper/loads.py:1-70, src/schedule.py:1-75, src/gemma/order.py:28-107.
